# Will this change to a Trainium2 kernel pass its check?

The kernel runs 3 model parts in a row (vith, minicpm2, bitnet) on the 8 cores of one Trainium2 chip. It is written with Tile and Bass and kept as a source tree under src/, which a build step joins into one file. The check builds it, runs it in the instruction-level simulator with the race detector on, and compares the outputs with a reference. The source before the change passes.

## The change

~~~diff
--- a/src/bitnet/plan.py
+++ b/src/bitnet/plan.py
@@ -21,7 +21,7 @@
     a.buf("b_vn", (PAST, PAIRS, c.HD), BF16, "m_qkvB", "b_attn")
     a.buf("b_wqkv", (P, c.TILES, Q_OWN + 2 * KV_OWN), BF16, "m_qkvA", "b_qkv")
     a.buf("b_wo", (P, c.TILES, Q_OWN), BF16, "m_ffnA", "b_out")
-    a.buf("b_wg", (P, c.TILES, FF_OWN), BF16, "m_ffnB2", "b_ffn")
+    a.buf("b_wg", (P, c.TILES, FF_OWN), BF16, "m_ffnA1", "b_ffn")
     a.buf("b_wu", (P, c.TILES, FF_OWN), BF16, "b_attn", "b_ffn")
     a.buf("b_wd", (c.FF_P, CORES, c.FF_TILES, Q_OWN), BF16, "b_out", "end")
     a.buf("b_rope", (P, P), BF16, "start", "b_attn")
--- a/src/common/consts.py
+++ b/src/common/consts.py
@@ -7,7 +7,6 @@
     arena.buf("ones", (P, P), BF16, first, last)
     arena.buf("ones32", (P, P), F32, first, last)
     arena.buf("power", (P, P), F32, first, last)
-    arena.buf("warm", (P, 512), BF16, first, last)
     arena.buf("causal", (P, P), BF16, first, last)
 def make(k):
     nc = k.nc
@@ -16,6 +15,5 @@
     nc.vector.memset(k.buf("ones")[:], 1.0)
     nc.vector.memset(k.buf("ones32")[:], 1.0)
     nc.vector.memset(k.buf("power")[:], -0.5)
-    nc.vector.memset(k.buf("warm")[:], 1.0)
     masks.make_causal_mask(nc, k.buf("causal")[:], NEVER)
 
--- a/src/common/matmul.py
+++ b/src/common/matmul.py
@@ -17,9 +17,10 @@
         if i % n == n - 1 or i == last:
             yield
 def keep_warm(k, n):
-    out = k.bank("mm", (128, 512)) if n else None
+    out = k.bank("mm", (128, 4, 128)) if n else None
     for _ in range(n):
-        k.nc.tensor.matmul(out, lhsT=k.buf("ident")[:], rhs=k.buf("warm")[:], start=True, stop=True)
+        ident = k.buf("ident")[:]
+        k.nc.tensor.matmul(out, lhsT=ident, rhs=ident.unsqueeze(1).broadcast_to([128, 4, 128]), start=True, stop=True)
 def fold(nc, out, ident, parts):
     accumulate(nc, out, [(ident, p) for p in parts])
 
--- a/src/minicpm2/out_proj.py
+++ b/src/minicpm2/out_proj.py
@@ -6,7 +6,7 @@
 from src.minicpm2.config import MIX_P, MIX_TILES
 def project(k, g, t):
     n = MIX_TILES
-    mix, mixT, w, part = (k.buf(x) for x in (f"m_mix{g.name}", f"m_mixT{t % 2}", "m_wo", "m_sum"))
+    mix, mixT, w, part = (k.buf(x) for x in (f"m_mix{g.name}", f"m_mixT{t % 2}", "m_wo", "m_part"))
     ps = k.bank("tr", (MIX_P, n, P), BF16)
     for i in range(n):
         k.nc.tensor.transpose(ps[:, i, :], mix[:, t - g.first, i * MIX_P : (i + 1) * MIX_P], k.buf("ident")[:])
--- a/src/minicpm2/plan.py
+++ b/src/minicpm2/plan.py
@@ -15,7 +15,7 @@
 ]
 OUT_LOADS = [Load("m_wo", "minicpm2_w_o", p=MIX_P)]
 DOWN_LOADS = [Load("m_wdown", "minicpm2_w_down", p=c.FF_P)]
-PHASES = {"A": ("v_ffnB", "m_qkvA", "m_qkvB", "m_ffnA", "m_ffnB"), "B": ("m_qkvA", "m_qkvB", "m_ffnA2", "b_attn", "b_out")}
+PHASES = {"A": ("v_ffnB", "m_qkvA", "m_qkvB", "m_ffnA", "m_ffnB"), "B": ("m_qkvA", "m_qkvB", "m_ffnA", "b_attn", "b_out")}
 def plan(a):
     a.buf("m_cs_rows", (P, 2, CHUNKS, TURNED), BF16, "start", "v_attn")
     a.buf("m_cs", (P, 2, 2, c.T), BF16, "start", "m_qkvB")
@@ -25,22 +25,21 @@
     a.buf("m_wo", (MIX_P, MIX_TILES, c.D), BF16, "v_qkv", "m_ffnA2")
     for i in range(2):
         a.buf(f"m_mixT{i}", (MIX_P, MIX_TILES, P), BF16, "m_qkvA", "m_ffnA2")
-    a.buf("m_sum", (P, CORES, c.TILES, GROUPS[0].mine), BF16, "m_qkvA", "m_ffnA2")
     a.buf("m_wgu", (P, 2, c.TILES, c.FF_TILES * c.FF_P), BF16, "v_out", "b_out")
     a.buf("m_wdown", (c.FF_P, c.FF_TILES, c.D), BF16, "v_ffnA", "b_out")
     a.buf("m_qA", (P, c.T), BF16, "m_qkvA", "m_qkvB")
     a.buf("m_qB", (c.HD, c.T), BF16, "m_qkvA", "m_qkvB")
     a.buf("m_kk", (P, c.T), BF16, "m_qkvA", "m_qkvB")
     a.buf("m_v", (P, CHUNKS, c.HD), BF16, "m_qkvA", "m_qkvB")
-    a.buf("m_part", (P, CORES, c.TILES, GROUPS[0].mine), BF16, "m_ffnA", "b_out")
+    a.buf("m_part", (P, CORES, c.TILES, GROUPS[0].mine), BF16, "m_qkvA", "b_out")
     for g in GROUPS:
         n, (arrive, attn, out, ffn, leave) = g.mine, PHASES[g.name]
-        a.buf(f"m_x{g.name}", (P, c.TILES, n), BF16, arrive, "b_qkv")
+        a.buf(f"m_x{g.name}", (P, c.TILES, n), BF16, arrive, "m_ffnA")
         a.buf(f"m_h{g.name}", (P, c.TILES, n), BF16, arrive, attn)
         a.buf(f"m_mix{g.name}", (P, g.chunks, c.COLS), BF16, attn, out)
         a.buf(f"m_x1{g.name}", (P, c.TILES, n), F32, out, leave)
         a.buf(f"m_h2{g.name}", (P, c.TILES, n), BF16, out, ffn)
-        down.plan(a, c, g, *{"A": ("m_ffnA", "m_ffnA"), "B": ("m_ffnB2", "b_out")}[g.name])
+        down.plan(a, c, g, *{"A": ("m_ffnA", "m_ffnA2"), "B": ("m_ffnA2", "b_out")}[g.name])
         a.buf(f"m_y{g.name}", (P, c.TILES, n), BF16, leave, "b_ffn")
         a.buf(f"m_rows{g.name}", (n, c.D + (1024 if g is GROUPS[0] else 0)), BF16, leave, "b_ffn")
 def load_hidden(k, stream):
--- a/src/schedule.py
+++ b/src/schedule.py
@@ -6,7 +6,7 @@
 from src.bitnet import plan as b_plan
 from src.bitnet import qkv as b_qkv
 from src.bitnet import rope as b_rope
-from src.common import consts, vectors
+from src.common import consts, down, vectors
 from src.common.exchange import Wire
 from src.common.groups import A, B
 from src.common.matmul import keep_warm
@@ -33,7 +33,7 @@
 from src.vith.config import C as V
 PHASES = [
     "start", "v_qkv", "v_attn", "v_out", "v_ffnA", "v_ffnB",
-    "m_qkvA", "m_qkvB", "m_ffnA", "m_ffnA2", "m_ffnB", "m_ffnB2", "b_qkv", "b_attn", "b_out", "b_ffn", "end",
+    "m_qkvA", "m_qkvB", "m_ffnA", "m_ffnA1", "m_ffnA2", "m_ffnB", "m_ffnB2", "b_qkv", "b_attn", "b_out", "b_ffn", "end",
 ]
 DRAM = {"y0": (V.T, V.D), "y1": (M.T, M.D)}
 SENDS = 25
@@ -78,8 +78,8 @@
 WINDOWS = [
     900, *[430] * 5, 400, 400,
     *[350] * 3, *[350] * 5,
-    *[300] * 4, *[265] * 9,
-    1400, 700, 900, 900, 1100, 1100, 0,
+    *[300] * 4, *[455] * 10,
+    700, 900, 900, 1000, 1000, 0,
 ]
 def load_later(k, stream):
     issue = lambda loads: lambda: stream.issue(loads)
@@ -116,42 +116,44 @@
     script = [(1, second, 1), (2, second, 0), *spread(stream.windows(5), 4, times=5), *spread(first, 5, times=4)]
     run(weave(m_attention.run(k, A), *spread(warm(k, 3), 2, times=3), *script))
 def minicpm2(k, stream):
-    run(m_out_proj.project(k, A, 1), m_qkv.heads(k, B))
-    norms, ffn = m_out_proj.normalize(k, A), m_ffn.run(k, A)
+    run(m_out_proj.project(k, A, 1))
+    rows = chain(*(v_handover.turn_rows(k, g) for g in (A, B)))
+    run(weave(m_qkv.heads(k, B), (2, rows, 2), (4, rows, 0)))
+    norms, second, ffn = m_out_proj.normalize(k, A), m_out_proj.normalize(k, B), m_ffn.run(k, A)
     m_out_proj.finish(k, A)
     run(limit(norms, 1))
-    run(weave(m_attention.run(k, B), (1, norms, 1), (2, norms, 0), *spread(stream.windows(4), 5, times=4)))
-    loads, scale = stream.windows(9), b_qkv.scale_weights(k)
-    run(weave(ffn, *spread(loads, 1, times=9), *spread(scale, 4, times=10, count=2)))
+    first = m_out_proj.project(k, B, B.first)
+    script = [(1, norms, 1), (2, norms, 0), *spread(stream.windows(4), 5, times=4), *spread(first, 5, times=4)]
+    run(weave(m_attention.run(k, B), *script))
+    run(m_out_proj.project(k, B, B.first + 1))
+    loads, scale = stream.windows(10), b_qkv.scale_weights(k)
+    send = chain(call(gpsimd_behind, k, down.hidden(k, M, A, 0)), call(v_handover.send_rows, k))
+    script = [(1, send, 0), (6, chain(call(m_out_proj.finish, k, B), limit(second, 1)), 0), (7, second, 1), (8, second, 0)]
+    store = chain(call(gpsimd_behind, k, down.hidden(k, M, A, 3)), call(v_handover.store, k))
+    script += [*spread(loads, 1, times=10), *spread(scale, 9, times=5, count=4), (10, store, 0)]
+    run(weave(ffn, *script))
     m_ffn.send(k, A)
-    run(*(m_out_proj.project(k, B, t) for t in B.range))
 def minicpm2_to_bitnet(k, stream):
-    run(weave(b_norm_in.run(k), (1, limit(k.keys, 3), 0)))
-    run(k.keys)
-    m_out_proj.finish(k, B)
-    norms = m_out_proj.normalize(k, B)
-    run(limit(norms, 2))
+    ffn = m_ffn.run(k, B)
+    run(limit(ffn, 4))
+    run(b_norm_in.run(k), k.keys, limit(ffn, 2))
     b_norm_in.in_order(k)
-    run(stream.windows(1))
     b_qkv.run(k)
     b_qkv.send(k)
-    run(norms, m_handover.turn_rows(k, A))
+    run(m_handover.turn_rows(k, A))
     b_norm_in.send_rows(k)
-    run(*(v_handover.turn_rows(k, g) for g in (A, B)))
-    v_handover.send_rows(k)
     m_handover.send_rows(k, A)
-    ffn = m_ffn.run(k, B)
-    run(limit(ffn, 1), stream.windows(1))
+    run(limit(ffn, 2), stream.windows(1))
     b_attention.turn_heads(k)
     run(weave(b_attention.attend(k), *spread(stream.windows(2), 1, times=2)))
     b_attention.send(k)
-    v_handover.store(k)
     m_handover.store(k, A)
-    run(weave(limit(ffn, 4), *spread(stream.windows(2), 1, times=2)))
+    run(weave(ffn, *spread(stream.windows(2), 1, times=2)))
+    m_ffn.send(k, B)
     b_out_proj.project(k)
     b_out_proj.send(k)
-    run(ffn)
-    m_ffn.send(k, B)
+    m_handover.finish(k, B)
+    run(m_handover.turn_rows(k, B))
 def bitnet(k, stream):
     b_out_proj.turn(k)
     run(stream.windows(1))
@@ -159,9 +161,8 @@
     for half in b_ffn.HALVES:
         b_ffn.up(k, half)
         b_ffn.send(k, half)
-    m_handover.finish(k, B)
-    run(m_handover.turn_rows(k, B))
     m_handover.send_rows(k, B)
+    keep_warm(k, 4)
     b_ffn.down(k)
     m_handover.store(k, B)
     b_ffn.output(k, k.outs[2])
--- a/src/vith/plan.py
+++ b/src/vith/plan.py
@@ -50,7 +50,7 @@
         a.buf(f"v_x1{g.name}", (P, c.TILES, n), F32, "v_out", after)
         a.buf(f"v_h2{g.name}", (P, c.TILES, n), BF16, "v_out", ffn)
         down.plan(a, c, g, ffn, ffn)
-        a.buf(f"v_rows{g.name}", (n, c.D), BF16, "m_ffnB", "b_attn")
+        a.buf(f"v_rows{g.name}", (n, c.D), BF16, "m_qkvB", "m_ffnA")
 def w_up(k):
     return k.buf("v_hidden")[:, 0, :].rearrange("p (k n) -> p k n", k=c.TILES)
 def w_down(k):
~~~

## Review

The change moves phases, tile lifetimes, gpsimd orders and the matrix operand of keep_warm. Which files make up src/, and so where do the arena, the exchange and the schedule lie?

~~~text
$ wc -l src/*
    1 src/NAME
   89 src/bitnet/attention.py
   21 src/bitnet/cache.py
   13 src/bitnet/config.py
   51 src/bitnet/ffn.py
   31 src/bitnet/norm_in.py
   41 src/bitnet/out_proj.py
   51 src/bitnet/plan.py
   29 src/bitnet/qkv.py
   22 src/bitnet/rope.py
  206 src/build.py
   68 src/common/arena.py
   31 src/common/banks.py
   20 src/common/consts.py
   14 src/common/dims.py
   37 src/common/down.py
   73 src/common/exchange.py
   28 src/common/groups.py
   19 src/common/kernel.py
   19 src/common/layer.py
   24 src/common/matmul.py
   57 src/common/norms.py
    3 src/common/order.py
   10 src/common/output.py
   14 src/common/pipeline.py
   21 src/common/residual.py
   26 src/common/root.py
   63 src/common/softmax.py
   84 src/common/stream.py
   20 src/common/transpose.py
   32 src/common/vectors.py
   29 src/common/weave.py
   30 src/main.py
   17 src/minicpm2/attention.py
    6 src/minicpm2/config.py
   33 src/minicpm2/ffn.py
   13 src/minicpm2/handover.py
    9 src/minicpm2/norm_in.py
   26 src/minicpm2/out_proj.py
   49 src/minicpm2/plan.py
   41 src/minicpm2/qkv.py
   40 src/minicpm2/rope.py
  167 src/schedule.py
   23 src/vith/attention.py
    2 src/vith/config.py
   34 src/vith/ffn.py
   18 src/vith/handover.py
   60 src/vith/norm_in.py
   15 src/vith/out_proj.py
   60 src/vith/plan.py
   28 src/vith/qkv.py
 1918 total
~~~

The listing shows src/common/exchange.py among the files. Hazard on order: sends and receives of Wire may match by count, and their semaphores may be reused. How does Wire count, wait and order its sends?

~~~text
$ cat -n src/common/exchange.py | sed -n '1,73p'
1	from dataclasses import dataclass
2	from src.common.dims import BF16, F32, P, WORLD
3	BOXES = {
4	    "A0": (P, 3072),
5	    "A1": (P, 3840),
6	    "B0": (P, 3072),
7	    "B1": (P, 3072),
8	    "X": (P, 320),
9	}
10	SCALES = {"A": 0, "B": 32}
11	FLOATS = {"scales": (64, 256), "sums": (8, 96)}
12	def plan(arena, first, last):
13	    for name, (p, cols) in BOXES.items():
14	        arena.buf(f"box_{name}", (p, cols), BF16, first, last)
15	    for name, shape in FLOATS.items():
16	        arena.buf(f"box_{name}", shape, F32, first, last)
17	@dataclass
18	class Move:
19	    out: object
20	    src: object
21	    how: dict
22	def gather(out, src, pattern):
23	    return Move(out, src, dict(repeat=pattern))
24	def scatter(out, src, pattern):
25	    return Move(out, src, dict(rearrange=pattern))
26	class Wire:
27	    def __init__(self, k, stack, sends, dram):
28	        self.dram = {name: k.nc.dram_tensor(name, list(shape), BF16) for name, shape in dram.items()}
29	        boxes = [k.buf(f"box_{name}")[:] for name in (*BOXES, *FLOATS)]
30	        whole = [t[tuple(slice(None) for _ in t.shape)] for t in self.dram.values()]
31	        self.cc = stack.enter_context(k.tc.collective(replica_groups=WORLD, shared_outs=[*boxes, *whole], sems=sends))
32	        self.sems = list(self.cc.sems)
33	    def take(self):
34	        return self.sems.pop(0)
35	    def begin(self, *moves):
36	        return self._add((self.take(), 0, []), moves)
37	    def finish(self, begun, *moves):
38	        sem, total, outs = self._add(begun, moves)
39	        self.cc.wait_inc(sem, total, acquire=outs)
40	    def send(self, *moves):
41	        self.finish(self.begin(*moves))
42	    def _add(self, begun, moves):
43	        sem, total, outs = begun
44	        for m in moves:
45	            total += self.cc.remote_dma_broadcast_einops(m.out, m.src, remote_sem=sem, **m.how)
46	        return sem, total, [*outs, *(m.out for m in moves)]
47	    @property
48	    def sent(self):
49	        return self.cc.last_trigger
50	def box(k, name, *dims):
51	    n, letters = 1, "abcd"[: len(dims)]
52	    for d in dims:
53	        n *= d
54	    v = k.buf(f"box_{name}")[:, :n]
55	    if len(dims) == 1:
56	        return v
57	    sizes = dict(zip(letters[:-1], dims))
58	    return v.rearrange(f"p ({' '.join(letters)}) -> p {' '.join(letters)}", **sizes)
59	def tiles(out, src):
60	    flat = src.rearrange("p m t -> p (m t)")
61	    return gather(out.rearrange("p r m t -> p r (m t)"), flat, "R p f -> S p R f")
62	def scale_row(k, group, n):
63	    at = SCALES[group]
64	    return k.buf("box_scales")[at : at + 1, : n * 8].rearrange("p (r m) -> p r m", m=n)
65	def scales(k, group, row):
66	    return gather(scale_row(k, group, row.shape[1]), row, "R p n -> S p R n")
67	def sums(k, row):
68	    return gather(k.buf("box_sums")[:], row, "R p n -> S (R p) n")
69	def scatter_tiles(k, out, src):
70	    flat = lambda t: t.rearrange("p r m t -> p r (m t)")
71	    k.wire.send(scatter(flat(out), flat(src), "R p S f -> S p R f"))
72	def scatter_mix(k, out, src):
73	    k.wire.send(scatter(out, src, "R (S j) t n -> S (t j) R n"))
~~~

Hazard on the hidden tiles: the change calls down.hidden(k, M, A, i). Which tiles does down.py plan, and does it have a function named hidden?

~~~text
$ cat -n src/common/down.py | sed -n '1,37p'
1	from src.common.dims import BANK_F32, BF16, CORES, P
2	from src.common.matmul import accumulate, accumulate_last, fold
3	def plan(arena, cfg, g, first, last):
4	    arena.buf(f"{cfg.name}_hid{g.name}", (cfg.FF_P, cfg.FF_TILES - 1, g.tokens), BF16, first, last)
5	    arena.buf(f"{cfg.name}_last{g.name}", (cfg.FF_P, g.tokens), BF16, first, last)
6	def hidden(k, cfg, g, f):
7	    last = f == cfg.FF_TILES - 1
8	    return k.buf(f"{cfg.name}_last{g.name}")[:] if last else k.buf(f"{cfg.name}_hid{g.name}")[:, f, :]
9	def partial(k, name, moving, w, buffers, part):
10	    nc, (rows, tokens), n = k.nc, moving[0].shape, part.shape[2]
11	    step = BANK_F32 // tokens
12	    for a in range(0, n, step):
13	        tiles = min(step, n - a)
14	        bank, acc = k.banks.whole("mm", (P, tiles, tokens))
15	        out = part[:, :, a : a + tiles, :].rearrange("p s m t -> p m s t")
16	        moved = acc.rearrange("p m (s t) -> p m s t", s=CORES)
17	        def fill():
18	            groups = []
19	            for m in range(tiles):
20	                cols = slice((a + m) * P, (a + m + 1) * P)
21	                groups.append((acc[:, m, :], [(w[:rows, i, cols], x) for i, x in enumerate(moving)]))
22	            if not a:
23	                return accumulate_last(nc, groups)
24	            return [accumulate(nc, *g) for g in groups][-1]
25	        def move(on_dve):
26	            return nc.vector.tensor_copy(out, moved) if on_dve else nc.scalar.copy(out, moved)
27	        k.pipeline.step(name, (bank, *buffers), fill, move)
28	        yield
29	def project(k, cfg, g, w, w_tile, part):
30	    moving = [hidden(k, cfg, g, f) for f in range(cfg.FF_TILES)]
31	    buffers = [k.buf(f"{cfg.name}_{n}{g.name}") for n in ("hid", "last")]
32	    yield from partial(k, "down", moving, w, (*buffers, w_tile, part), part[:])
33	def folded(k, recv):
34	    tiles, mine = recv.shape[2], recv.shape[3]
35	    acc = k.bank("ac", (P, tiles, mine))
36	    fold(k.nc, acc.rearrange("p m t -> p (m t)"), k.buf("ident")[:], [recv[:, r, :, :].rearrange("p m t -> p (m t)") for r in range(CORES)])
37	    return acc
~~~

Hazard on order: gpsimd_behind and the weave generators set where work falls. What does the whole of weave.py hold?

~~~text
$ grep -rnE . src/common/weave.py
1:def run(*stages):
2:    for s in stages:
3:        for _ in s:
4:            pass
5:def chain(*stages):
6:    for s in stages:
7:        yield from s
8:def call(f, *args):
9:    f(*args)
10:    yield
11:def limit(steps, n):
12:    for _ in range(n):
13:        if next(steps, "end") == "end":
14:            return
15:        yield
16:def weave(main, *script):
17:    at = {}
18:    for n, steps, count in script:
19:        at.setdefault(n, []).append((steps, count))
20:    n = 0
21:    for n, _ in enumerate(main, 1):
22:        for steps, count in at.pop(n, ()):
23:            yield from limit(steps, count or 10**6)
24:        yield
25:    for n in sorted(at):
26:        for steps, count in at[n]:
27:            yield from limit(steps, count or 10**6)
28:def spread(steps, first, every=1, times=100, count=1):
29:    return [(first + i * every, steps, count) for i in range(times)]
~~~

down.py 6 to 8 define hidden. The change has minicpm2/out_proj.py line 9 take m_part in place of m_sum. What does out_proj.py send, and to which box?

~~~text
$ cat -n src/minicpm2/out_proj.py | sed -n '1,26p'
1	from src.common import down, norms, vectors
2	from src.common.dims import BF16, CORES, OWN, P
3	from src.common.exchange import box, scatter_tiles, tiles
4	from src.common.residual import add_scaled
5	from src.minicpm2.config import C as c
6	from src.minicpm2.config import MIX_P, MIX_TILES
7	def project(k, g, t):
8	    n = MIX_TILES
9	    mix, mixT, w, part = (k.buf(x) for x in (f"m_mix{g.name}", f"m_mixT{t % 2}", "m_wo", "m_sum"))
10	    ps = k.bank("tr", (MIX_P, n, P), BF16)
11	    for i in range(n):
12	        k.nc.tensor.transpose(ps[:, i, :], mix[:, t - g.first, i * MIX_P : (i + 1) * MIX_P], k.buf("ident")[:])
13	    k.copy(mixT[:], ps)
14	    yield
15	    rows = slice((t - g.first) * OWN, (t - g.first + 1) * OWN)
16	    yield from down.partial(k, "out", [mixT[:, i, :] for i in range(n)], w, (mixT, w, part), part[:, :, :, rows])
17	    if t == g.range[-1]:
18	        scatter_tiles(k, box(k, f"{g.name}1", CORES, c.TILES, g.mine), part[:])
19	def finish(k, g):
20	    acc = down.folded(k, box(k, f"{g.name}1", CORES, c.TILES, g.mine))
21	    add_scaled(k, k.buf(f"m_x1{g.name}")[:], acc, c.Y_SCALE, k.buf(f"m_x{g.name}")[:])
22	def normalize(k, g):
23	    x1, h2 = k.buf(f"m_x1{g.name}")[:], k.buf(f"m_h2{g.name}")[:]
24	    k.nc.vector.tensor_mul(h2, x1, norms.over_tokens(vectors.cols(k, "minicpm2_g_m"), g.mine))
25	    begun = k.wire.begin(tiles(box(k, f"{g.name}0", CORES, c.TILES, g.mine), h2))
26	    yield from norms.follow(k, begun, g.name, norms.square(k, x1), range(c.TILES), c.EPS)
~~~

Hazard: a box may be overwritten by a sender before its reader ends. Which boxes does minicpm2/ffn.py use for groups A and B, and how many steps does its generator have?

~~~text
$ cat -n src/minicpm2/ffn.py | sed -n '1,33p'
1	from src.common import down, norms
2	from src.common.dims import ACT, ALU, CORES, F32, P
3	from src.common.exchange import box, scatter_tiles
4	from src.common.groups import by_owner
5	from src.common.matmul import accumulate
6	from src.minicpm2.config import C as c
7	def up(k, g):
8	    nc, h, w = k.nc, box(k, f"{g.name}0", CORES, c.TILES, g.mine), k.buf("m_wgu")
9	    both = k.scratch((P, g.tokens), F32, "norm_both", 2)
10	    for f in range(c.FF_TILES):
11	        cols = slice(f * c.FF_P, (f + 1) * c.FF_P)
12	        gate, rise = (k.bank("mm", (c.FF_P, g.tokens)) for _ in range(2))
13	        accumulate(nc, gate, [(w[:, 0, m, cols], by_owner(h, m)) for m in range(c.TILES)])
14	        if f == 0:
15	            r = norms.rows_of(k, g)
16	            nc.vector.scalar_tensor_tensor(both[:], r, 0.5, r, ALU.mult, ALU.mult)
17	        pair = k.scratch((P, 2, g.tokens), F32, "row32", 3)
18	        t, s = pair[: c.FF_P, 0, :], pair[: c.FF_P, 1, :]
19	        nc.vector.tensor_mul(t, gate, r[: c.FF_P, :])
20	        nc.scalar.activation(t, t, ACT.Tanh, scale=0.5)
21	        nc.vector.tensor_mul(s, gate, both[: c.FF_P, :])
22	        nc.vector.scalar_tensor_tensor(s, t, 1.0, s, ALU.add, ALU.mult)
23	        yield
24	        accumulate(nc, rise, [(w[:, 1, m, cols], by_owner(h, m)) for m in range(c.TILES)])
25	        nc.vector.tensor_mul(down.hidden(k, c, g, f), s, rise)
26	        yield
27	def run(k, g):
28	    yield from up(k, g)
29	    yield from down.project(k, c, g, k.buf("m_wdown"), k.buf("m_wdown"), k.buf("m_part"))
30	def send(k, g):
31	    scatter_tiles(k, arrived(k, g), k.buf("m_part")[:])
32	def arrived(k, g):
33	    return box(k, "A1", CORES, c.TILES, g.mine)
~~~

Hazard on gpsimd order: the change adds gpsimd_behind on hidden tiles inside the ffn. What is the whole text of order.py?

~~~text
$ grep -rnE . src/common/order.py
1:def gpsimd_behind(k, value):
2:    touched = k.scratch((1, 1), value.dtype, "touched", 1)
3:    k.nc.gpsimd.tensor_copy(touched[:], value[:1, :1])
~~~

minicpm2/ffn.py yields at line 23, before line 25 writes hidden 0, while weave.py 21 to 24 run script entry 1 right after that first yield. The change's gpsimd_behind (order.py 3) thus reads hidden 0 of group A before its write. Where does lib/ treat a read of a tile without a writer?

~~~text
$ grep -rnE '[Uu]ninit|[Uu]nwritten|never written|before (it is |being )?writ|not (been )?written|without (a )?(prior )?write|read before|read-before' lib/concourse
(library or docs, not printed)
~~~

The lib grep pointed to bass_interp_rust.pyi 453 to 462 and tile_autobufs.py 3926; it shows an uninitialized-read check on by default that raises. On the hazard of box reuse, which boxes do the bitnet files send to and read?

~~~text
$ grep -rnE 'box\(|wire\.|scatter_|scales\(|sums\(|tiles\(k|arrived' src/bitnet
src/bitnet/norm_in.py:13:    acc = down.folded(k, ffn.arrived(k, A))
src/bitnet/norm_in.py:15:    begun = k.wire.begin(tiles(box(k, "A0", CORES, n, OWN), h))
src/bitnet/norm_in.py:21:    k.wire.finish(begun, scales(k, "A", norms.turn(k, r)))
src/bitnet/norm_in.py:25:    k.wire.send(scatter(box(k, "X", Q_OWN), rows, "R j (S n) -> S (R j) n"))
src/bitnet/norm_in.py:27:    src = box(k, "A0", CORES, n, OWN)[:, :SENDERS, :, :].rearrange("p r m j -> p m r j")
src/bitnet/attention.py:13:    for rows, heads in zip(qkv.arrived(k), (c.HEADS, KV, KV)):
src/bitnet/attention.py:89:    k.wire.send(gather(box(k, "A0", CORES, COLS), flat, "R p f -> S p R f"))
src/bitnet/ffn.py:36:    moves, every = [], box(k, "A0", CORES, c.FF_TILES, c.T)
src/bitnet/ffn.py:41:    k.wire.send(*moves)
src/bitnet/ffn.py:43:    hid, w, acc = box(k, "A0", CORES, c.FF_TILES, c.T), k.buf("b_wd"), k.bank("mm", (c.T, Q_OWN))
src/bitnet/ffn.py:48:    every = box(k, "B0", CORES, Q_OWN)[: c.T]
src/bitnet/out_proj.py:11:    src = box(k, "A0", CORES, c.HEADS, SEQ).rearrange("p r h b -> p h r b")
src/bitnet/out_proj.py:18:    nc.vector.tensor_add(x1[:], acc, box(k, "X", Q_OWN)[: c.T])
src/bitnet/out_proj.py:23:    begun = k.wire.begin(gather(box(k, "B1", CORES, Q_OWN)[: c.T], k.buf("b_x1h")[:], "R p n -> S p R n"))
src/bitnet/out_proj.py:24:    k.wire.finish(begun, sums(k, norms.turn(k, k.buf("b_ssq")[:])))
src/bitnet/out_proj.py:26:    nc, rows, cols, step = k.nc, box(k, "B1", c.D)[: c.T, :], k.buf("b_h2T"), c.TILES // 4
src/bitnet/qkv.py:16:def arrived(k):
src/bitnet/qkv.py:18:    every = box(k, "A1", CORES * (Q_OWN + 2 * KV_OWN))[:SEQ, :]
src/bitnet/qkv.py:25:    for rows, n in zip(arrived(k), (Q_OWN, KV_OWN, KV_OWN)):
src/bitnet/qkv.py:29:    k.wire.send(*moves)
~~~

The bitnet grep shows A1, A0, X, B1 and B0 in use. The phase of hidden tiles is set by down.plan. Where does docs/ say what a read of unwritten or foreign bytes does?

~~~text
$ grep -rnE '[Uu]ninit|[Uu]nwritten|another tensor|read before|never written|offset=' docs
(library or docs, not printed)
~~~

The step numbers of weave depend on FF_TILES and the layer sizes. What are FF_TILES, FF_P and the config values in src/?

~~~text
$ grep -rnE 'FF_TILES|FF_P\b|\bC = |Layer\(|TILES =' src
src/minicpm2/config.py:2:C = Layer("minicpm2", T=512, D=1536, HEADS=3, HD=64, FF_P=120, FF_TILES=4, EPS=1e-6, SCALE=0.125, Y_SCALE=0.194)
src/minicpm2/config.py:5:IN_TILES = 10
src/minicpm2/config.py:6:MIX_P, MIX_TILES = 96, Q // 96
src/minicpm2/plan.py:17:DOWN_LOADS = [Load("m_wdown", "minicpm2_w_down", p=c.FF_P)]
src/minicpm2/plan.py:29:    a.buf("m_wgu", (P, 2, c.TILES, c.FF_TILES * c.FF_P), BF16, "v_out", "b_out")
src/minicpm2/plan.py:30:    a.buf("m_wdown", (c.FF_P, c.FF_TILES, c.D), BF16, "v_ffnA", "b_out")
src/minicpm2/ffn.py:10:    for f in range(c.FF_TILES):
src/minicpm2/ffn.py:11:        cols = slice(f * c.FF_P, (f + 1) * c.FF_P)
src/minicpm2/ffn.py:12:        gate, rise = (k.bank("mm", (c.FF_P, g.tokens)) for _ in range(2))
src/minicpm2/ffn.py:18:        t, s = pair[: c.FF_P, 0, :], pair[: c.FF_P, 1, :]
src/minicpm2/ffn.py:19:        nc.vector.tensor_mul(t, gate, r[: c.FF_P, :])
src/minicpm2/ffn.py:21:        nc.vector.tensor_mul(s, gate, both[: c.FF_P, :])
src/common/down.py:4:    arena.buf(f"{cfg.name}_hid{g.name}", (cfg.FF_P, cfg.FF_TILES - 1, g.tokens), BF16, first, last)
src/common/down.py:5:    arena.buf(f"{cfg.name}_last{g.name}", (cfg.FF_P, g.tokens), BF16, first, last)
src/common/down.py:7:    last = f == cfg.FF_TILES - 1
src/common/down.py:30:    moving = [hidden(k, cfg, g, f) for f in range(cfg.FF_TILES)]
src/common/layer.py:9:    FF_P: int
src/common/layer.py:10:    FF_TILES: int
src/vith/config.py:2:C = Layer("vith", T=512, D=1280, HEADS=2, HD=80, FF_P=128, FF_TILES=5, EPS=1e-6, SCALE=0.111803399)
src/vith/plan.py:16:    ("vith_b_up", c.FF_TILES, P),
src/vith/plan.py:34:    a.buf("v_bup", (P, c.FF_TILES), F32, "v_qkv", "v_ffnB")
src/vith/plan.py:39:    a.buf("v_hidden", (P, 2, c.FF_TILES * c.D), BF16, "start", "v_ffnB")
src/vith/plan.py:57:    return k.buf("v_hidden")[:, 1, :].rearrange("p (k n) -> p k n", k=c.FF_TILES)
src/vith/ffn.py:9:    nc, w, n = k.nc, plan.w_up(k), c.FF_TILES
src/vith/ffn.py:20:    for f in range(c.FF_TILES):
src/bitnet/config.py:3:C = Layer("bitnet", T=96, D=2560, HEADS=20, HD=128, FF_P=128, FF_TILES=4, EPS=1e-6, SCALE=0.088388348)
src/bitnet/config.py:4:IN_TILES = 12
src/bitnet/config.py:12:FF_LAST = FF_OWN - 3 * C.FF_P
src/bitnet/plan.py:26:    a.buf("b_wd", (c.FF_P, CORES, c.FF_TILES, Q_OWN), BF16, "b_out", "end")
src/bitnet/plan.py:44:    a.buf("b_hid", (c.FF_P, c.FF_TILES, c.T), BF16, "b_ffn", "end")
src/bitnet/plan.py:47:    tile, full = k.buf("b_wd"), c.FF_P * (c.FF_TILES - 1)
src/bitnet/plan.py:49:    copies = [(tile[:, :, f, :], rows[:, f * c.FF_P : (f + 1) * c.FF_P, :].rearrange("r p n -> p r n")) for f in range(c.FF_TILES - 1)]
src/bitnet/plan.py:50:    copies.append((tile[:FF_LAST, :, c.FF_TILES - 1, :], rows[:, full:, :].rearrange("r p n -> p r n")))
src/bitnet/ffn.py:9:    return [(f * c.FF_P, min(c.FF_P, FF_OWN - f * c.FF_P)) for f in range(c.FF_TILES)]
src/bitnet/ffn.py:10:HALVES = (range(0, 2), range(2, c.FF_TILES))
src/bitnet/ffn.py:12:    nc, h, acc = k.nc, k.buf("b_h2T"), k.bank("mm", (c.FF_P, len(half), c.T))
src/bitnet/ffn.py:19:        return [(c.FF_P, slice(0, 2), slice(0, 2))]
src/bitnet/ffn.py:20:    return [(n, slice(i, i + 1), slice(f, f + 1)) for i, (f, n) in enumerate(((2, c.FF_P), (3, FF_LAST)))]
src/bitnet/ffn.py:23:    a = k.scratch((c.FF_P, n_tiles, c.T), F32, "row32", 3)
src/bitnet/ffn.py:36:    moves, every = [], box(k, "A0", CORES, c.FF_TILES, c.T)
(41 lines in all)
~~~

minicpm2/config.py line 2 gives FF_TILES 4, so slice 0 of minicpm2_hidA is written after the first yield. The docs grep pointed to 02-tile.md line 48: overlapping offset tiles get waits at a first write. What does 02-tile.md say of a first access that is a read?

~~~text
$ cat -n docs/trainium-docs/programming-models/02-tile.md | sed -n '44,72p'
(library or docs, not printed)
~~~

Line 48 of 02-tile.md gives waits to a first write, and by bass_interp_rust.pyi 461 to 462 a read of unwritten or foreign bytes raises by default. What the build does with an earlier read stays open between a build stop and a simulator error. The question now is what the check reports for the changed kernel.

## Verdict

1. The change weaves (1, send, 0) into m_ffn.run(k, A); send starts with gpsimd_behind on down.hidden(k, M, A, 0), and order.py 3 copies one element of it on gpsimd.
2. weave.py 21 to 23 runs entry 1 after the first yield of the main generator. minicpm2/ffn.py yields first at line 23, while line 25, after it, writes hidden 0. FF_TILES is 4, so down.py 8 gives slice 0 of minicpm2_hidA. No earlier write of minicpm2_hidA appears in the lines read.
3. The copy is traced before the write, so Tile can order only the write behind the read. 02-tile.md 48 gives waits to a first write. By bass_interp_rust.pyi 461 to 462 a read of unwritten or foreign bytes raises by default. A build stop remains open, since no line read settles it; the simulator error is weighed as more likely.
4. hidden 3 is minicpm2_lastA (down.py 8), written before the eighth yield; entry 10 comes after it.
5. Boxes: project for B sends to B1 and finish for B reads it; normalize for B writes B0 with scales at row 32, apart from row 0 of A. m_ffn.send for B writes A1 after b_attention.send, and b_out_proj.send uses B1. These look ordered.
6. Open: m_xB, m_part, v_rows and b_wg placement, the peak size, the load windows and the broadcast operand of keep_warm were not worked through.

Forecast: bad read.

## The check

~~~text
tile_stack_vith_minicpm2_bitnet.py: 49 modules, 1761 lines
E   concourse.bass_interp.WorkerFailure: Worker process crashed during simulation: 1 (exit code 1), 2 (exit code 1), 3 (exit code 1), 4 (exit code 1), 5 (exit code 1), 6 (exit code 1), 7 (exit code 1), 8 (exit code 1)
E   Worker 1 raised RuntimeError: Attempt to read data for sbuf tensor minicpm2_hidA_2504 (id: 229) accessed memory that's uninitialized [len(self.mem_ids) = 298]
E   caused by RuntimeError: in instruction I-2532: OpDebugInfo(OpDebugInfoData { op_name: None, tensorizer_id: None, filename: Some("tile_stack_vith_minicpm2_bitnet.py"), lineno: Some(271), bass_funcname: Some("common_order__gpsimd_behind"), kernel_name: Some("test_tile_stack_vith_minicpm2_bitnet:timed_kernel"), 
E   (The other workers' errors are in this exception's `raised`, and on stderr.)
1 failed
~~~

## Finding the cause

The run names minicpm2_hidA and common_order__gpsimd_behind: the simulator reads it unwritten. On which line of the changed schedule.py does that entry of the script stand?

~~~text
$ grep -rnE 'gpsimd_behind|script = |script \+=' src/schedule.py
13:from src.common.order import gpsimd_behind
109:    script = [*spread(stream.windows(2), 4, times=2), (5, first, 2), (6, first, 1), (7, first, 0)]
116:    script = [(1, second, 1), (2, second, 0), *spread(stream.windows(5), 4, times=5), *spread(first, 5, times=4)]
126:    script = [(1, norms, 1), (2, norms, 0), *spread(stream.windows(4), 5, times=4), *spread(first, 5, times=4)]
130:    send = chain(call(gpsimd_behind, k, down.hidden(k, M, A, 0)), call(v_handover.send_rows, k))
131:    script = [(1, send, 0), (6, chain(call(m_out_proj.finish, k, B), limit(second, 1)), 0), (7, second, 1), (8, second, 0)]
132:    store = chain(call(gpsimd_behind, k, down.hidden(k, M, A, 3)), call(v_handover.store, k))
133:    script += [*spread(loads, 1, times=10), *spread(scale, 9, times=5, count=4), (10, store, 0)]
~~~

The grep shows the entry (1, send, 0) at schedule.py 131 and its gpsimd_behind at line 130. The patch moves that entry to the second yield. The question is whether the check then passes.

The message names SBUF tensor minicpm2_hidA, read uninitialized in common_order__gpsimd_behind (order.py 3). In the changed src/schedule.py, line 130 gives gpsimd_behind slice 0 of that tile, and line 131 runs it by entry (1, send, 0). weave.py 21 to 23 runs entry 1 after the first yield of m_ffn.run(k, A). That yield is line 23 of minicpm2/ffn.py in the pass f = 0; the tensor_mul that writes hidden 0 stands at line 25 and is traced on the way to the second yield, line 26. The read is thus traced before any write of the tile in this program, and nothing makes it wait for that write. The step number 1 in line 131 set it off.

~~~diff
--- a/src/schedule.py
+++ b/src/schedule.py
@@ -128,7 +128,7 @@
     run(m_out_proj.project(k, B, B.first + 1))
     loads, scale = stream.windows(10), b_qkv.scale_weights(k)
     send = chain(call(gpsimd_behind, k, down.hidden(k, M, A, 0)), call(v_handover.send_rows, k))
-    script = [(1, send, 0), (6, chain(call(m_out_proj.finish, k, B), limit(second, 1)), 0), (7, second, 1), (8, second, 0)]
+    script = [(2, send, 0), (6, chain(call(m_out_proj.finish, k, B), limit(second, 1)), 0), (7, second, 1), (8, second, 0)]
     store = chain(call(gpsimd_behind, k, down.hidden(k, M, A, 3)), call(v_handover.store, k))
     script += [*spread(loads, 1, times=10), *spread(scale, 9, times=5, count=4), (10, store, 0)]
     run(weave(ffn, *script))
~~~

With the entry at step 2, the gpsimd copy reads hidden 0 after line 25 of minicpm2/ffn.py has written it, so the uninitialized read should go away. The check likely passes; placement and load windows were not worked through and could still show another fault.

~~~text
tile_stack_vith_minicpm2_bitnet.py: 49 modules, 1761 lines
E   concourse.bass_interp.WorkerRaceCondition: Worker process crashed during simulation: 1 (exit code 1), 2 (exit code 1), 3 (exit code 1), 4 (exit code 1), 6 (exit code 1), 7 (exit code 1), 8 (exit code 1)
E   Worker 1 raised bass_rust.RaceCondition: Multi-core race on box_A1_648: prior op issued by core 0, current op issued by core 6 (detected on core 0)
E   WRITE(box_A1_648) without proper synchronization with prior op READ(box_A1_648) which is core 0 PE instruction #2841, but this WRITE is only synchronized with core 0 PE instructions through #2732.
E   Prior Instruction I-7628 :  PE Ldweights in=[dt.bfloat16@box_A1_648_set+2304:[[3840, 12], [1, 128]]] is_transpose=True tile_size=(32, 128) tile_position=(0, 0)  layer=timed_kernel
E   Current Instruction I-4416 :  PL RemoteDMABroadcastHostgenTriggerAnt wait:S[collective_15_88]>=48 out=[dt.bfloat16@box_A1_648_set:[[3840, 128], [1, 3072]]] in=[dt.bfloat16@m_part_1983_set:[[3072, 128], [1, 3072]]] contiguous_bytes=768 remote_sem=142 remote_sem_name=collective_19_88 local_sem_update=SyncUpdate(sync_type='semaphore', id=166, ant_name='DMAHOSTGEN1_88', update_mode='sem-add-imm', update_value=16, update_reg=None) src_stride_d=768 src_stride_i=262144 src_stride_j=0 dst_stride_s=768 dst_stride_i=262144 dst_stride_j=0 dim_i=128 dim_j=1 dst_shared=False cce=0 cce_dtype=0 replica_group_size=8 port_peer_only=False  layer=timed_kernel
E   Prior READ AP: PhysicalAccessPattern(ap=[[3840, 12], [1, 128]], offset=2304, dtype=dt.bfloat16, dynamic_ap_info=None, memref='box_A1_648', memsetref='box_A1_648_set', shape_register=None, bass_ap=None)
E   Current WRITE AP: PhysicalAccessPattern(ap=[[3840, 128], [1, 384]], offset=2304, dtype=dt.bfloat16, dynamic_ap_info=None, memref='box_A1_648', memsetref='box_A1_648_set', shape_register=None, bass_ap=None)
E   Shadow view of prior READ:1948
E   Shadow view of current WRITE:1249
E   Prior Instruction Traceback:
E     File "test_sim_stack_vith_minicpm2_bitnet.py", line 1161, in test_tile_stack_vith_minicpm2_bitnet
E       _rtest()
E     File "test_sim_stack_vith_minicpm2_bitnet.py", line 867, in test_tile_stack_vith_minicpm2_bitnet
E       _ret = tile_stack_vith_minicpm2_bitnet_kernel(tc, ins, outs)
E     File "src/main.py:30, in tile_stack_vith_minicpm2_bitnet_kernel
E       schedule__program(common_kernel__Kernel(tc, ins, outs, arena, banks, small), stack)
E     File "src/schedule.py:47, in schedule__program
E       schedule__minicpm2_to_bitnet(k, stream)
E     File "src/schedule.py:147, in schedule__minicpm2_to_bitnet
E       bitnet_attention__turn_heads(k)
E     File "src/bitnet/attention.py:15, in bitnet_attention__turn_heads
E       nc.tensor.transpose(ps[:, at + i, :], rows[:, i * bitnet_config__C.HD : (i + 1) * bitnet_config__C.HD], k.buf("ident")[:bitnet_config__SEQ, :bitnet_config__SEQ])
E   Current Instruction Traceback:
E     File "test_sim_stack_vith_minicpm2_bitnet.py", line 1161, in test_tile_stack_vith_minicpm2_bitnet
E       _rtest()
E     File "test_sim_stack_vith_minicpm2_bitnet.py", line 867, in test_tile_stack_vith_minicpm2_bitnet
E       _ret = tile_stack_vith_minicpm2_bitnet_kernel(tc, ins, outs)
E     File "src/main.py:30, in tile_stack_vith_minicpm2_bitnet_kernel
E       schedule__program(common_kernel__Kernel(tc, ins, outs, arena, banks, small), stack)
E     File "src/schedule.py:47, in schedule__program
E       schedule__minicpm2_to_bitnet(k, stream)
E     File "src/schedule.py:152, in schedule__minicpm2_to_bitnet
E       minicpm2_ffn__send(k, common_groups__B)
E     File "src/minicpm2/ffn.py:31, in minicpm2_ffn__send
E       common_exchange__scatter_tiles(k, minicpm2_ffn__arrived(k, g), k.buf("m_part")[:])
E     File "src/common/exchange.py:71, in common_exchange__scatter_tiles
E       k.wire.send(common_exchange__scatter(flat(out), flat(src), "R p S f -> S p R f"))
E     File "src/common/exchange.py:41, in send
E       self.finish(self.begin(*moves))
E     File "src/common/exchange.py:36, in begin
...
E       trigger = self.tc.nc.gpsimd.remote_dma_broadcast_einops(
E     File "concourse/bass.py", line 830, in remote_dma_broadcast_einops
E   (The other workers' errors are in this exception's `raised`, and on stderr.)
1 failed
~~~

The uninitialized read is gone; now core 6 writes box_A1 by m_ffn.send for B while core 0 may still read it in b_attention.turn_heads. What does turn_heads do, in lines 1 to 80 of bitnet/attention.py?

~~~text
$ cat -n src/bitnet/attention.py | sed -n '1,80p'
1	from src.bitnet import qkv
2	from src.bitnet.config import C as c
3	from src.bitnet.config import GROUP, KV, PAIRS, PAST, SEQ
4	from src.common.dims import ACT, ALU, AX, BF16, CORES, F32, P
5	from src.common.exchange import box, gather
6	COLS = c.HEADS * SEQ
7	HALF = COLS // 2
8	def turn_heads(k):
9	    nc, cols, turned = k.nc, k.buf("b_cols"), k.buf("b_turned")
10	    n = c.HEADS + 2 * KV
11	    ps = k.bank("tr", (P, n, SEQ), BF16)
12	    at = 0
13	    for rows, heads in zip(qkv.arrived(k), (c.HEADS, KV, KV)):
14	        for i in range(heads):
15	            nc.tensor.transpose(ps[:, at + i, :], rows[:, i * c.HD : (i + 1) * c.HD], k.buf("ident")[:SEQ, :SEQ])
16	        at += heads
17	    nc.vector.tensor_copy(cols[:], ps)
18	    qk = k.bank("mm", (P, c.HEADS + KV, SEQ))
19	    nc.tensor.matmul(qk, lhsT=k.buf("b_rope")[:], rhs=cols[:, : c.HEADS + KV, :], start=True, stop=True)
20	    nc.vector.tensor_scalar_mul(turned[:, : c.HEADS, :], qk[:, : c.HEADS, :], c.SCALE)
21	    nc.scalar.copy(turned[:, c.HEADS :, :], qk[:, c.HEADS :, :])
22	def grouped(v):
23	    return v.unsqueeze(2).broadcast_to([P, KV, GROUP, SEQ])
24	def by_group(v):
25	    return v.rearrange("p (h g) b -> p h g b", g=GROUP)
26	def pairs():
27	    return [(b * KV + h, slice(h * GROUP, (h + 1) * GROUP), b) for b in range(SEQ) for h in range(KV)]
28	def scores(k):
29	    nc, q, kT = k.nc, k.buf("b_turned")[:, : c.HEADS, :], k.buf("b_kT")
30	    cols = k.bank("sc", (PAST, c.HEADS, SEQ))
31	    for at, heads, b in pairs():
32	        nc.tensor.matmul(cols[:, heads, b], lhsT=kT[:, at, :], rhs=q[:, heads, b], start=True, stop=True)
33	    new = k.scratch((P, c.HEADS, SEQ), F32, "row32", 3)
34	    nc.vector.tensor_mul(by_group(new[:]), by_group(q), grouped(k.buf("b_turned")[:, c.HEADS :, :]))
35	    flat = k.scratch((PAST, c.HEADS, SEQ), F32, "row32", 3)
36	    nc.vector.tensor_copy(flat[:], cols)
37	    rows = k.bank("sc", (HALF, 2, PAST + 1))
38	    flat, new = (t[:].rearrange("p h b -> p (h b)") for t in (flat, new))
39	    halves = [slice(i * HALF, (i + 1) * HALF) for i in range(2)]
40	    for i, here in enumerate(halves):
41	        nc.tensor.matmul(rows[:, i, PAST:], lhsT=new[:, here], rhs=k.buf("ones32")[:, :1], start=True, stop=True)
42	    for i, here in enumerate(halves):
43	        nc.tensor.transpose(rows[:, i, :PAST], flat[:, here], k.buf("ident32")[:])
44	    return rows
45	def softmax(k, rows):
46	    nc = k.nc
47	    low = k.scratch((HALF, 2), F32, "b_low", 1)
48	    nc.vector.tensor_reduce(low[:], rows, AX.X, ALU.max, negate=True)
49	    p = k.scratch((HALF, 2, PAST + 1), BF16, "p", 3)
50	    inv = k.scratch((HALF, 2), F32, "b_total", 1)
51	    for i in range(2):
52	        nc.scalar.activation(p[:, i, :], rows[:, i, :], ACT.Exp, bias=low[:, i : i + 1], accum_out=inv[:, i : i + 1])
53	    nc.vector.reciprocal(inv[:], inv[:])
54	    return p, inv
55	def spread(k, name, column, dtype):
56	    nc = k.nc
57	    ident, ones = (("ident32", "ones32") if dtype == F32 else ("ident", "ones"))
58	    out = k.bank("mm", (P, 2, HALF))
59	    for i in range(2):
60	        diag = k.scratch((HALF, HALF), dtype, name, 2)
61	        nc.scalar.mul(diag[:], k.buf(ident)[:HALF, :HALF], column[:, i : i + 1])
62	        nc.tensor.matmul(out[:, i, :], lhsT=k.buf(ones)[:HALF, :], rhs=diag[:], start=True, stop=True)
63	    return out.rearrange("p a b -> p (a b)").rearrange("p (h b) -> p h b", b=SEQ)
64	def mix(k, p, inv):
65	    nc, v = k.nc, k.buf("b_vn")
66	    turned = k.bank("tr", (PAST, 2, HALF), BF16)
67	    for i in range(2):
68	        nc.tensor.transpose(turned[:, i, :], p[:, i, :PAST], k.buf("ident")[:HALF, :HALF])
69	    pT = k.scratch((PAST, c.HEADS, SEQ), BF16, "pT", 2)
70	    nc.vector.tensor_copy(pT[:].rearrange("p h b -> p (h b)"), turned.rearrange("p a b -> p (a b)"))
71	    acc = k.bank("ac", (c.HD, c.HEADS, SEQ))
72	    for at, heads, b in pairs():
73	        nc.tensor.matmul(acc[:, heads, b], lhsT=v[:, at, :], rhs=pT[:, heads, b], start=True, stop=True)
74	    last = k.scratch((HALF, 2), F32, "b_last", 1)
75	    nc.vector.tensor_copy(last[:], p[:, :, PAST])
76	    new = k.scratch((P, c.HEADS, SEQ), F32, "row32", 3)
77	    nc.vector.tensor_mul(by_group(new[:]), by_group(spread(k, "b_diag", last, BF16)), grouped(k.buf("b_cols")[:, c.HEADS + KV :, :]))
78	    share = spread(k, "b_diag32", inv, F32)
79	    nc.vector.tensor_add(new[:], acc, new[:])
80	    nc.vector.tensor_mul(k.buf("b_mix")[:], new[:], share)
~~~

What do b_out_proj.project and send read and write, since they now stand behind m_ffn.send for B?

~~~text
$ cat -n src/bitnet/out_proj.py | sed -n '1,41p'
1	from src.bitnet.config import C as c
2	from src.bitnet.config import Q_OWN, SEQ
3	from src.common import norms
4	from src.common.dims import ACT, BF16, CORES, F32, P
5	from src.common.exchange import box, gather, sums
6	from src.common.matmul import accumulate
7	def load_gain(k):
8	    k.nc.sync.dma_start(out=k.buf("b_gm")[:], in_=k.ins["bitnet_g_m"].partition_broadcast(c.T))
9	def project(k):
10	    nc, mixT, x1 = k.nc, k.buf("b_mixT"), k.buf("b_x1")
11	    src = box(k, "A0", CORES, c.HEADS, SEQ).rearrange("p r h b -> p h r b")
12	    out = mixT[:].rearrange("p h (r b) -> p h r b", b=SEQ)
13	    half = c.HEADS // 2
14	    nc.vector.tensor_copy(out[:, :half], src[:, :half])
15	    nc.scalar.copy(out[:, half:], src[:, half:])
16	    acc = k.bank("mm", (c.T, Q_OWN))
17	    accumulate(nc, acc, [(mixT[:, h, :], k.buf("b_wo")[:, h, :]) for h in range(c.HEADS)])
18	    nc.vector.tensor_add(x1[:], acc, box(k, "X", Q_OWN)[: c.T])
19	    nc.vector.tensor_mul(k.buf("b_x1h")[:], x1[:], k.buf("b_gm")[:])
20	    sq = k.scratch((c.T, Q_OWN), F32, "row32", 3)
21	    nc.scalar.activation(sq[:], x1[:], ACT.Square, accum_out=k.buf("b_ssq")[:])
22	def send(k):
23	    begun = k.wire.begin(gather(box(k, "B1", CORES, Q_OWN)[: c.T], k.buf("b_x1h")[:], "R p n -> S p R n"))
24	    k.wire.finish(begun, sums(k, norms.turn(k, k.buf("b_ssq")[:])))
25	def turn(k):
26	    nc, rows, cols, step = k.nc, box(k, "B1", c.D)[: c.T, :], k.buf("b_h2T"), c.TILES // 4
27	    for n, a in enumerate(range(0, c.TILES, step)):
28	        ps = k.bank("sc", (P, step, c.T), BF16)
29	        for i in range(step):
30	            nc.tensor.transpose(ps[:, i, :], rows[:, a + i :: c.TILES], k.buf("ident")[: c.T, : c.T])
31	        k.copy(cols[:, a : a + step, :], ps)
32	def inverse_rms(k):
33	    nc = k.nc
34	    total = k.bank("st", (c.T, 1))
35	    nc.tensor.matmul(total, lhsT=k.buf("box_sums")[:], rhs=k.buf("ones32")[:CORES, :1], start=True, stop=True)
36	    r = norms.inverse_root(k, total, c.D, c.EPS)
37	    nc.vector.tensor_scalar_mul(k.buf("b_rms_diag")[:], k.buf("ident32")[: c.T, : c.T], r)
38	def spread_rms(k):
39	    out = k.bank("st", (P, c.T))
40	    k.nc.tensor.matmul(out, lhsT=k.buf("ones32")[: c.T, :], rhs=k.buf("b_rms_diag")[:], start=True, stop=True)
41	    k.nc.scalar.copy(k.buf("b_rms")[:], out)
~~~

An order on gpsimd is needed before the send. Where does tile.py define wait_inc, whose docstring lists the instructions that wait for the arrivals?

~~~text
$ grep -rnE 'def wait_inc|def last_trigger|def manual_schedule|in program order' lib/concourse/tile.py
(library or docs, not printed)
~~~

Does main.py fix the schedule order?

~~~text
$ cat -n src/main.py | sed -n '1,30p'
1	from contextlib import ExitStack
2	from src import schedule
3	from src.bitnet import plan as b_plan
4	from src.common import consts, exchange, vectors
5	from src.common.arena import Arena
6	from src.common.banks import Banks
7	from src.common.kernel import Kernel
8	from src.minicpm2 import plan as m_plan
9	from src.vith import plan as v_plan
10	def input_shard_spec():
11	    return {**v_plan.SHARDS, **m_plan.SHARDS, **b_plan.SHARDS}
12	def make_plan():
13	    arena = Arena(schedule.PHASES)
14	    consts.plan(arena, schedule.PHASES[0], schedule.PHASES[-1])
15	    vectors.plan(arena, schedule.PHASES[0], schedule.PHASES[-1])
16	    vectors.declare([*v_plan.VECTORS, *m_plan.VECTORS, *b_plan.VECTORS])
17	    exchange.plan(arena, schedule.PHASES[0], schedule.PHASES[-1])
18	    v_plan.plan(arena)
19	    m_plan.plan(arena)
20	    b_plan.plan(arena)
21	    arena.solve()
22	    return arena
23	def tile_stack_vith_minicpm2_bitnet_kernel(tc, ins, outs):
24	    arena = make_plan()
25	    with ExitStack() as stack:
26	        arena.open(stack.enter_context(tc.tile_pool(name="arena", bufs=1)))
27	        small = stack.enter_context(tc.tile_pool(name="small", bufs=2))
28	        banks = Banks(tc, stack)
29	        stack.enter_context(tc.manual_schedule())
30	        schedule.program(Kernel(tc, ins, outs, arena, banks, small), stack)
~~~

attention.py 13 to 15 reads box A1, out_proj.py 14 and 15 read A0, and main.py 29 keeps the written order by manual_schedule. tile.py 727 defines wait_inc. The question is whether a gpsimd read of A0 before m_ffn.send for B orders the write of A1.

The race detector names a write of box_A1 by the m_ffn.send of B on core 6 (schedule.py 152, ffn.py 31 and 33) and a read of it on core 0 by turn_heads (attention.py 15, schedule.py 147). The write is ordered with PE of core 0 through #2732, the read is #2841. Before the change m_ffn.send for B stood after b_out_proj.send, whose source b_x1h derives from box A0 (out_proj.py 11 to 19), so gpsimd had waited for the attention arrivals of all cores, each sent after turn_heads. The change hoists the send to line 152, before b_out_proj.project. Its source m_part needs no arrival of box A0, so gpsimd can write A1 of a core that has not yet turned its heads.

~~~diff
--- a/src/schedule.py
+++ b/src/schedule.py
@@ -7,7 +7,7 @@
 from src.bitnet import qkv as b_qkv
 from src.bitnet import rope as b_rope
 from src.common import consts, down, vectors
-from src.common.exchange import Wire
+from src.common.exchange import Wire, box
 from src.common.groups import A, B
 from src.common.matmul import keep_warm
 from src.common.order import gpsimd_behind
@@ -149,6 +149,7 @@
     b_attention.send(k)
     m_handover.store(k, A)
     run(weave(ffn, *spread(stream.windows(2), 1, times=2)))
+    gpsimd_behind(k, box(k, "A0", 1))
     m_ffn.send(k, B)
     b_out_proj.project(k)
     b_out_proj.send(k)
~~~

The gpsimd copy reads box A0 after b_attention.send and so waits for its arrivals; with manual_schedule the send of B follows it on gpsimd, and the race on box_A1 should go away. The check likely passes. A race on another box, not worked through, would be the remaining risk.

~~~text
tile_stack_vith_minicpm2_bitnet.py: 49 modules, 1762 lines
E   concourse.bass_interp.WorkerRaceCondition: Worker process crashed during simulation: 3 (exit code 1), 4 (exit code 1), 5 (exit code 1), 6 (exit code 1), 7 (exit code 1), 8 (exit code 1)
E   Worker 3 raised bass_rust.RaceCondition: Multi-core race on box_A0_647: prior op issued by core 2, current op issued by core 0 (detected on core 2)
E   WRITE(box_A0_647) without proper synchronization with prior op READ(box_A0_647) which is core 2 Pool instruction #45, but this WRITE is only synchronized with core 2 Pool instructions through #44.
E   Prior Instruction I-4417 :  PL TensorCopy wait:S[DMAHOSTGEN0_88]>=144 out=[dt.bfloat16@touched_4416_set:[[1, 1], [1, 1]]] in=[dt.bfloat16@box_A0_647_set:[[3072, 1], [1, 1]]]  update:S[Pool_88]++1 layer=timed_kernel
E   Current Instruction I-4618 :  PL RemoteDMABroadcastHostgenTriggerAnt wait:S[DVE_88]>=283 out=[dt.bfloat16@box_A0_647_set:[[3072, 128], [384, 8], [1, 192]]] in=[dt.bfloat16@b_hid_4526_set:[[384, 128], [1, 192]]] contiguous_bytes=384 remote_sem=144 remote_sem_name=collective_21_88 local_sem_update=SyncUpdate(sync_type='semaphore', id=165, ant_name='DMAHOSTGEN0_88', update_mode='sem-add-imm', update_value=16, update_reg=None) src_stride_d=0 src_stride_i=262144 src_stride_j=0 dst_stride_s=768 dst_stride_i=262144 dst_stride_j=0 dim_i=128 dim_j=1 dst_shared=False cce=0 cce_dtype=0 replica_group_size=8 port_peer_only=False  layer=timed_kernel
E   Prior READ AP: PhysicalAccessPattern(ap=[[3072, 1], [1, 1]], offset=0, dtype=dt.bfloat16, dynamic_ap_info=None, memref='box_A0_647', memsetref='box_A0_647_set', shape_register=None, bass_ap=None)
E   Current WRITE AP: PhysicalAccessPattern(ap=[[3072, 128], [1, 192]], offset=0, dtype=dt.bfloat16, dynamic_ap_info=None, memref='box_A0_647', memsetref='box_A0_647_set', shape_register=None, bass_ap=None)
E   Shadow view of prior READ:2291
E   Shadow view of current WRITE:1740
E   Prior Instruction Traceback:
E     File "test_sim_stack_vith_minicpm2_bitnet.py", line 1161, in test_tile_stack_vith_minicpm2_bitnet
E       _rtest()
E     File "test_sim_stack_vith_minicpm2_bitnet.py", line 867, in test_tile_stack_vith_minicpm2_bitnet
E       _ret = tile_stack_vith_minicpm2_bitnet_kernel(tc, ins, outs)
E     File "src/main.py:30, in tile_stack_vith_minicpm2_bitnet_kernel
E       schedule__program(common_kernel__Kernel(tc, ins, outs, arena, banks, small), stack)
E     File "src/schedule.py:47, in schedule__program
E       schedule__minicpm2_to_bitnet(k, stream)
E     File "src/schedule.py:152, in schedule__minicpm2_to_bitnet
E       common_order__gpsimd_behind(k, common_exchange__box(k, "A0", 1))
E     File "src/common/order.py:3, in common_order__gpsimd_behind
E       k.nc.gpsimd.tensor_copy(touched[:], value[:1, :1])
E   Current Instruction Traceback:
E     File "test_sim_stack_vith_minicpm2_bitnet.py", line 1161, in test_tile_stack_vith_minicpm2_bitnet
E       _rtest()
E     File "test_sim_stack_vith_minicpm2_bitnet.py", line 867, in test_tile_stack_vith_minicpm2_bitnet
E       _ret = tile_stack_vith_minicpm2_bitnet_kernel(tc, ins, outs)
E     File "src/main.py:30, in tile_stack_vith_minicpm2_bitnet_kernel
E       schedule__program(common_kernel__Kernel(tc, ins, outs, arena, banks, small), stack)
E     File "src/schedule.py:48, in schedule__program
E       schedule__bitnet(k, stream)
E     File "src/schedule.py:164, in schedule__bitnet
E       bitnet_ffn__send(k, half)
E     File "src/bitnet/ffn.py:41, in bitnet_ffn__send
E       k.wire.send(*moves)
E     File "src/common/exchange.py:41, in send
E       self.finish(self.begin(*moves))
E     File "src/common/exchange.py:36, in begin
E       return self._add((self.take(), 0, []), moves)
E     File "src/common/exchange.py:45, in _add
...
E       trigger = self.tc.nc.gpsimd.remote_dma_broadcast_einops(
E     File "concourse/bass.py", line 830, in remote_dma_broadcast_einops
E   (The other workers' errors are in this exception's `raised`, and on stderr.)
1 failed
~~~

The race on box_A1 is not reported now; the one reported is that the added gpsimd read of A0 is not known finished when b_ffn.send writes A0. Where is b_mixT, the DVE and ACT copy of A0, planned and used?

~~~text
$ grep -rnE 'b_mixT|b_x1h|b_out_proj\.|m_ffn\.send|gpsimd_behind|m_handover\.finish' src
src/schedule.py:13:from src.common.order import gpsimd_behind
src/schedule.py:58:    b_out_proj.load_gain(k)
src/schedule.py:130:    send = chain(call(gpsimd_behind, k, down.hidden(k, M, A, 0)), call(v_handover.send_rows, k))
src/schedule.py:132:    store = chain(call(gpsimd_behind, k, down.hidden(k, M, A, 3)), call(v_handover.store, k))
src/schedule.py:135:    m_ffn.send(k, A)
src/schedule.py:152:    gpsimd_behind(k, box(k, "A0", 1))
src/schedule.py:153:    m_ffn.send(k, B)
src/schedule.py:154:    b_out_proj.project(k)
src/schedule.py:155:    b_out_proj.send(k)
src/schedule.py:156:    m_handover.finish(k, B)
src/schedule.py:159:    b_out_proj.turn(k)
src/schedule.py:161:    b_out_proj.inverse_rms(k)
src/common/order.py:1:def gpsimd_behind(k, value):
src/bitnet/plan.py:39:    a.buf("b_mixT", (P, c.HEADS, c.T), BF16, "b_out", "b_out")
src/bitnet/plan.py:41:    a.buf("b_x1h", (c.T, Q_OWN), BF16, "b_out", "b_ffn")
src/bitnet/out_proj.py:10:    nc, mixT, x1 = k.nc, k.buf("b_mixT"), k.buf("b_x1")
src/bitnet/out_proj.py:19:    nc.vector.tensor_mul(k.buf("b_x1h")[:], x1[:], k.buf("b_gm")[:])
src/bitnet/out_proj.py:23:    begun = k.wire.begin(gather(box(k, "B1", CORES, Q_OWN)[: c.T], k.buf("b_x1h")[:], "R p n -> S p R n"))
~~~

tile.py 727 defines wait_inc. Which instructions does its docstring name as waiting for the arrivals?

~~~text
$ cat -n lib/concourse/tile.py | sed -n '727,800p'
(library or docs, not printed)
~~~

plan.py 39 keeps b_mixT in phase b_out, and the docstring of wait_inc says that later local accesses of acquired buffers wait for the arrivals. The question is whether gpsimd behind b_mixT, a local copy of A0, orders the send of B with no Pool read of the box.

The detector names Pool instruction #45 on core 2, the copy from box_A0 that the last patch added at schedule.py 152, and the write of box_A0 by b_ffn.send of core 0 (schedule.py 164). That write is ordered only through Pool #44, so the later sends carry no proof that this read is complete. The fault below it remains the change's hoist of m_ffn.send for B ahead of b_out_proj.project and b_out_proj.send: nothing then holds the write of A1 behind the attention arrivals. In out_proj.py 14, DVE copies the first half of A0 into the local tile b_mixT and waits for these arrivals. A gpsimd read of b_mixT waits for DVE, and the box itself keeps just its DVE and ACT readers in project.

~~~diff
--- a/src/schedule.py
+++ b/src/schedule.py
@@ -7,7 +7,7 @@
 from src.bitnet import qkv as b_qkv
 from src.bitnet import rope as b_rope
 from src.common import consts, down, vectors
-from src.common.exchange import Wire, box
+from src.common.exchange import Wire
 from src.common.groups import A, B
 from src.common.matmul import keep_warm
 from src.common.order import gpsimd_behind
@@ -149,9 +149,9 @@
     b_attention.send(k)
     m_handover.store(k, A)
     run(weave(ffn, *spread(stream.windows(2), 1, times=2)))
-    gpsimd_behind(k, box(k, "A0", 1))
+    b_out_proj.project(k)
+    gpsimd_behind(k, k.buf("b_mixT")[:, 0, :])
     m_ffn.send(k, B)
-    b_out_proj.project(k)
     b_out_proj.send(k)
     m_handover.finish(k, B)
     run(m_handover.turn_rows(k, B))
~~~

Gpsimd waits for the DVE copy of A0 into b_mixT, hence for the arrivals of b_attention.send, and then sends B; the Pool read of box A0 is gone. Both reported races likely go away and the check likely passes, with the send of B still ahead of b_out_proj.send.

~~~text
tile_stack_vith_minicpm2_bitnet.py: 49 modules, 1762 lines
Relative error of output 0 in the simulator: 3.502e-03
Relative error of output 1 in the simulator: 3.964e-03
Relative error of output 2 in the simulator: 6.576e-03
1 passed
~~~

The fix was run again with one part left out at a time (lines of the changed kernel):
- src/schedule.py:131: needed; without it: E   concourse.bass_interp.WorkerFailure: Worker process crashed during simulation: 1 (exit code 1), 2 (exit code 1), 3 (exit code 1), 4 (exit code 1), 5 (exit code 1), 6 (exit code 1), 7 (exit code 1)
- src/schedule.py:152: needed; without it: E   AssertionError: Releasing unallocated Tile BassTileRelease(name='I-6277', opcode='TileRelease', engine=EngineType.SP, debug=OpDebugInfo(op_name=None, tensorizer_id=None, filename='
- src/schedule.py:153: not needed, the check passes without it.

What is left of the fix, which passes:

~~~diff
--- a/src/schedule.py
+++ b/src/schedule.py
@@ -128,7 +128,7 @@
     run(m_out_proj.project(k, B, B.first + 1))
     loads, scale = stream.windows(10), b_qkv.scale_weights(k)
     send = chain(call(gpsimd_behind, k, down.hidden(k, M, A, 0)), call(v_handover.send_rows, k))
-    script = [(1, send, 0), (6, chain(call(m_out_proj.finish, k, B), limit(second, 1)), 0), (7, second, 1), (8, second, 0)]
+    script = [(2, send, 0), (6, chain(call(m_out_proj.finish, k, B), limit(second, 1)), 0), (7, second, 1), (8, second, 0)]
     store = chain(call(gpsimd_behind, k, down.hidden(k, M, A, 3)), call(v_handover.store, k))
     script += [*spread(loads, 1, times=10), *spread(scale, 9, times=5, count=4), (10, store, 0)]
     run(weave(ffn, *script))
@@ -149,6 +149,8 @@
     b_attention.send(k)
     m_handover.store(k, A)
     run(weave(ffn, *spread(stream.windows(2), 1, times=2)))
+    b_out_proj.project(k)
+    gpsimd_behind(k, k.buf("b_mixT")[:, 0, :])
     m_ffn.send(k, B)
     b_out_proj.project(k)
     b_out_proj.send(k)
~~~

## Why

Entry (1, send, 0) read slice 0 of minicpm2_hidA on gpsimd before line 25 of minicpm2/ffn.py wrote it; the first run reports this, and with entry 2 it is gone. Then m_ffn.send for B on core 6 raced on box_A1 with turn_heads on core 0. A Pool copy of box_A0 ahead of it raced with b_ffn.send. With b_out_proj.project and a gpsimd copy of b_mixT ahead, the check passed; no run isolates that copy.

The verdict was right, but step 5 took the A1 write as ordered; b_attention.send on the sending core did not order it behind another core's turn_heads.

Here the A1 send raced when it followed b_attention.send without waiting for data from box A0; it held behind the gpsimd copy of b_mixT and, before the change, behind the send of b_x1h, both made from A0.

Read before the verdict: src/common/exchange.py:1-73, src/common/down.py:1-37, src/minicpm2/out_proj.py:1-26, src/minicpm2/ffn.py:1-33, docs/trainium-docs/programming-models/02-tile.md:44-72.
